# Will this change to a Trainium2 kernel pass its check?

The kernel runs 3 model parts in a row (stable3, qwenmoe, mobilellm) on the 8 cores of one Trainium2 chip. It is written with Tile and Bass and kept as a source tree under src/, which a build step joins into one file. The check builds it, runs it in the instruction-level simulator with the race detector on, and compares the outputs with a reference. The source before the change passes.

## The change

~~~diff
--- a/src/common/arena.py
+++ b/src/common/arena.py
@@ -14,7 +14,7 @@
     "ss_row": ([1, 48], F32), "ss_all": ([8, 48], F32), "h4a": ([128, 8, 48], BF16), "h4b": ([128, 48], BF16), "rdiag": ([48, 48], F32),
     "r4": ([128, 48], F32), "gate4": ([128, 144], F32), "up4": ([128, 144], F32), "silu4": ([128, 144], F32), "hid4": ([128, 3, 48], BF16),
     "part4": ([48, 1152], BF16), "got4": ([48, 8, 144], BF16), "y2": ([48, 144], BF16), "out2": ([48, 1152], BF16),
-    "got1": ([96, 2048], BF16), "ht2": ([128, 8, 192], BF16), "gotf": ([48, 8, 144], BF16), "gq": ([48, 1922], BF16),
+    "probe": ([128, 2], BF16), "probe_all": ([128, 8, 2], BF16), "got1": ([96, 2048], BF16), "ht2": ([128, 8, 192], BF16), "gotf": ([48, 8, 144], BF16), "gq": ([48, 1922], BF16),
     "out0": ([96, 2560], BF16), "out1": ([96, 2048], BF16),
 }
 ZONES = {
--- a/src/common/exchange.py
+++ b/src/common/exchange.py
@@ -3,6 +3,7 @@
 from concourse.replica_groups import get_cc_xor_peer_info
 from src.common.kit import CORES, F32
 LANDINGS = {
+    "probe": ("probe_all",),
     "y0 parts": ("got1",), "h2": ("ht2",), "y0 rows": ("out0",), "y1 parts": ("gotf",), "qkv parts": ("gq",), "mix": ("mt_all",),
     "h4": ("h4a", "h4b", "ss_all"), "mlp parts": ("got4",), "row parts": ("got_a", "got_o"), "y2 rows": ("out2",), "rest rows": ("out0", "out1"),
 }
@@ -18,11 +19,15 @@
     def __exit__(self, *what):
         return self.opened.__exit__(*what)
     def at(self, name):
+        self.name = name
         self.came, self.tensors = self.sem[name], [self.mem[t] for t in LANDINGS[name]]
         return self
     def broadcast(self, dst, src, **pattern):
         return self.cc.remote_dma_broadcast_einops(dst, src, remote_sem=self.came, **pattern)
     def expect(self, count):
+        if self.name in ("probe", "y0 parts", "h2", "y1 parts", "qkv parts", "mix", "h4", "mlp parts", "row parts"):
+            self.cc.wait_inc(self.came, count, block_collective=True, acquire=[t[:] for t in self.tensors])
+            return
         self.cc.wait_inc(self.came, count, acquire=[t[:] for t in self.tensors])
     def rows_to_owners(self, *pairs):
         n = 0
--- a/src/schedule.py
+++ b/src/schedule.py
@@ -26,11 +26,13 @@
     with mem.stack, tc.manual_schedule(engines={EngineType.Pool, EngineType.SP}), Exchange(kit) as x:
         kit.stream = Stream(kit, loads(ins))
         consts.embed(kit)
+        kit.nc.gpsimd.memset(mem["probe"][:], 0.0)
+        x.at("probe").slots_to_all(mem["probe_all"], mem["probe"])
         first_layer(kit, mem, x)
         second_layer(kit, mem, x)
         third_layer(kit, mem, x)
 def first_layer(kit, mem, x):
-    stable3.run(kit, "qw_gate11")
+    stable3.run(kit, "qw_up11")
     x.at("y0 parts").rows_to_owners((mem["got1"], mem["part1"]))
 def second_layer(kit, mem, x):
     vectors.spread(kit)
~~~

## Review

The diff adds a probe broadcast, switches most waits to block_collective=True and moves the stable3.run label. What do the whole of the exchange class and its wait calls look like in src/common/exchange.py?

~~~text
$ cat -n src/common/exchange.py | sed -n '1,80p'
1	import concourse.bass as bass
2	from concourse.engine_type import EngineType
3	from concourse.replica_groups import get_cc_xor_peer_info
4	from src.common.kit import CORES, F32
5	LANDINGS = {
6	    "y0 parts": ("got1",), "h2": ("ht2",), "y0 rows": ("out0",), "y1 parts": ("gotf",), "qkv parts": ("gq",), "mix": ("mt_all",),
7	    "h4": ("h4a", "h4b", "ss_all"), "mlp parts": ("got4",), "row parts": ("got_a", "got_o"), "y2 rows": ("out2",), "rest rows": ("out0", "out1"),
8	}
9	class Exchange:
10	    def __init__(self, kit):
11	        self.kit, self.mem = kit, kit.mem
12	        names = dict.fromkeys(t for ts in LANDINGS.values() for t in ts)
13	        self.opened = kit.tc.collective(replica_groups=[list(range(CORES))], shared_outs=[kit.mem[t][:] for t in names], sems=len(LANDINGS))
14	    def __enter__(self):
15	        self.cc = self.opened.__enter__()
16	        self.sem = dict(zip(LANDINGS, self.cc.sems))
17	        return self
18	    def __exit__(self, *what):
19	        return self.opened.__exit__(*what)
20	    def at(self, name):
21	        self.came, self.tensors = self.sem[name], [self.mem[t] for t in LANDINGS[name]]
22	        return self
23	    def broadcast(self, dst, src, **pattern):
24	        return self.cc.remote_dma_broadcast_einops(dst, src, remote_sem=self.came, **pattern)
25	    def expect(self, count):
26	        self.cc.wait_inc(self.came, count, acquire=[t[:] for t in self.tensors])
27	    def rows_to_owners(self, *pairs):
28	        n = 0
29	        for dst, src in pairs:
30	            for half in range(2):
31	                rows = slice(48 * half, 48 * half + 48)
32	                n += self.broadcast(dst[rows, :], src[rows, :], rearrange="R (S t) n -> S (R t) n", sizes={"t": 6})
33	        self.expect(n)
34	    def features_to_owners(self, dst, src, width):
35	        self.expect(self.broadcast(dst[:], src[0:48, :], rearrange="R q (S n) -> S q R n", sizes={"n": width}))
36	    def sequences_to_owners(self, dst, src):
37	        self.expect(self.broadcast(dst[:].bitcast(F32), src[:].bitcast(F32), rearrange="R (S t) n -> S (R t) n", sizes={"t": 6}))
38	    def slots_to_all(self, dst, src):
39	        flat = src[:] if len(src.shape) == 2 else src[:].rearrange("p k t -> p (k t)")
40	        self.expect(self.broadcast(dst[:], flat, repeat="R p f -> S p R f"))
41	    def mine_to_all(self, slots, stack, pay, row, rows):
42	        n = self.broadcast(slots[:], pay[:, 0, :], repeat="R p f -> S p R f")
43	        n += self.broadcast(stack[:], pay[:16, 1, :], repeat="R q f -> S (R q) f")
44	        n += self.broadcast(rows[:], row[:], repeat="R o f -> S (R o) f")
45	        self.expect(n)
46	    def to_rank0(self, pieces):
47	        for arm in self.kit.tc.SwitchCoreId([EngineType.Pool], n=128):
48	            rank = arm.logical % CORES
49	            peer = get_cc_xor_peer_info(arm.logical, rank, node_id_4=arm.node_id_4)
50	            to = {"rid": peer.peer_routing_id, "pnc": peer.peer_pid, "write_sem": self.came.sem}
51	            moves = [([bass.Src(src)], [bass.Dst(place(rank), **to)]) for place, src in pieces]
52	            self.cc.remote_dma_fused([bass.RemoteDMATransfer(pieces=moves, dma_engine_mask=peer.peer_dma_mask)])
53	            if rank == 0:
54	                come = [get_cc_xor_peer_info(arm.logical + r, r, node_id_4=arm.node_id_4).peer_dma_mask for r in range(CORES)]
55	                self.expect(sum(bin(m).count("1") for m in come))
56	def row_pieces(out, src, blocks, width, first=0):
57	    def place(half, n):
58	        return lambda r: out[48 * half + 6 * r:48 * half + 6 * r + 6, first + width * n:first + width * n + width]
59	    return [(place(half, n), src[32 * n + 6 * half:32 * n + 6 * half + 6, 0:width]) for n in range(blocks) for half in range(2)]
~~~

The lines show that every wait goes through expect at lines 25 to 26, with the whole landing tiles acquired, and that the semaphore count follows the length of LANDINGS. What do the libraries define for block_collective, wait_inc and the sems of a collective, and in which files?

~~~text
$ grep -rnE 'block_collective|def wait_inc|def collective\b|remote_dma_broadcast_einops' lib/concourse
(library or docs, not printed)
~~~

The preceding search placed the body of wait_inc at lines 727 to 806 of lib/concourse/tile.py. How does the blocking wait differ from the default one in ordering later sends?

~~~text
$ cat -n lib/concourse/tile.py | sed -n '680,759p'
(library or docs, not printed)
~~~

The same search showed data_deps_only set from block_collective at line 802 of lib/concourse/tile.py. What does the rest of wait_inc do with that flag?

~~~text
$ cat -n lib/concourse/tile.py | sed -n '760,839p'
(library or docs, not printed)
~~~

The diff changes the top of src/schedule.py. In what order do the layers, exchanges and stream calls run, and what precedes the added probe?

~~~text
$ cat -n src/schedule.py | sed -n '1,64p'
1	from concourse.engine_type import EngineType
2	from src.common import consts, outputs, vectors
3	from src.common.arena import Arena
4	from src.common.exchange import Exchange, row_pieces
5	from src.common.kit import Kit
6	from src.common.lines import Line
7	from src.common.stream import Stream
8	from src.mobilellm import attend, finish, keys, mlp, out, project
9	from src.mobilellm import config as mobilellm_config
10	from src.mobilellm.config import MINE
11	from src.qwenmoe import config as qwenmoe_config
12	from src.qwenmoe import head
13	from src.qwenmoe import layer as qwenmoe
14	from src.stable3 import config as stable3_config
15	from src.stable3 import layer as stable3
16	from src.stable3 import rest as stable3_rest
17	def loads(ins):
18	    b = qwenmoe_config.loads_down(ins, "b", qwenmoe_config.B)
19	    return (stable3_config.loads(ins) + qwenmoe_config.loads_in(ins) + qwenmoe_config.loads_down(ins, "a", qwenmoe_config.A)
20	            + mobilellm_config.loads_project(ins) + mobilellm_config.loads_past(ins, "k") + mobilellm_config.loads_past(ins, "v")
21	            + b[:2] + mobilellm_config.loads_out(ins) + b[2:] + mobilellm_config.loads_mlp(ins) + stable3_rest.loads(ins))
22	def run(tc, ins, outs):
23	    kit = Kit(tc, ins, outs)
24	    mem = kit.mem = Arena(kit.nc)
25	    kit.lines = {name: Line(tc, name) for name in ("xin", "tab", "vin", "small", "place", "pe", "act", "dve", "pool")}
26	    with mem.stack, tc.manual_schedule(engines={EngineType.Pool, EngineType.SP}), Exchange(kit) as x:
27	        kit.stream = Stream(kit, loads(ins))
28	        consts.embed(kit)
29	        first_layer(kit, mem, x)
30	        second_layer(kit, mem, x)
31	        third_layer(kit, mem, x)
32	def first_layer(kit, mem, x):
33	    stable3.run(kit, "qw_gate11")
34	    x.at("y0 parts").rows_to_owners((mem["got1"], mem["part1"]))
35	def second_layer(kit, mem, x):
36	    vectors.spread(kit)
37	    head.run(kit)
38	    x.at("h2").slots_to_all(mem["ht2"], mem["h2t"])
39	    qwenmoe.run(kit, "mo_k")
40	    x.at("y1 parts").features_to_owners(mem["gotf"], mem["part_a"], MINE)
41	def third_layer(kit, mem, x):
42	    nc, outs = kit.nc, kit.outs
43	    project.run(kit, "qw_down_b1")
44	    x.at("qkv parts").sequences_to_owners(mem["gq"], mem["pq"])
45	    x.at("y0 rows").to_rank0(row_pieces(mem["out0"], mem["y0"], 4, 512))
46	    keys.run(kit)
47	    attend.run(kit, "mo_up")
48	    x.at("mix").slots_to_all(mem["mt_all"], mem["mt"])
49	    qwenmoe.rest_begin(kit)
50	    out.run(kit, "mo_down")
51	    x.at("h4").mine_to_all(mem["h4a"], mem["h4b"], mem["pay"], mem["ss_row"], mem["ss_all"])
52	    qwenmoe.rest_end(kit)
53	    mlp.run(kit, "st_rest")
54	    x.at("mlp parts").features_to_owners(mem["got4"], mem["part4"], MINE)
55	    stable3_rest.run(kit)
56	    x.at("row parts").rows_to_owners((mem["got_a"], mem["part_a"]), (mem["got_o"], mem["part_o"]))
57	    finish.run(kit)
58	    x.at("y2 rows").to_rank0([(lambda r: mem["out2"][:, MINE * r:MINE * r + MINE], mem["y2"][:])])
59	    nc.sync.dma_start(out=outs[2][:, :], in_=mem["out2"][:])
60	    outputs.rows(kit)
61	    x.at("rest rows").to_rank0(row_pieces(mem["out1"], mem["y1a"], 3, 384) + row_pieces(mem["out1"], mem["y1b"], 2, 448, 1152)
62	                               + row_pieces(mem["out0"], mem["y0r"], 1, 512, 2048))
63	    nc.sync.dma_start(out=outs[0][:, :], in_=mem["out0"][:])
64	    nc.sync.dma_start(out=outs[1][:, :], in_=mem["out1"][:])
~~~

The exchange class uses kit.mem tiles whose placement is not yet seen, and the diff adds probe and probe_all in src/common/arena.py. How are tiles placed, and which zones and overlaps does the file set?

~~~text
$ cat -n src/common/arena.py | sed -n '1,57p'
1	from contextlib import ExitStack
2	from src.common.consts import WIDTH
3	from src.common.kit import BF16, F32
4	FIXED = {
5	    "tab32": ([128, WIDTH], F32), "tab16": ([128, WIDTH], BF16), "place": ([128, 4, 96], BF16), "minus_half": ([128, 12], F32),
6	    "stat": ([128, 64], F32), "x_all": ([96, 2560], BF16), "vec_in": ([10, 512], BF16), "rows": ([4, 864], BF16), "gates_in": ([96, 3], BF16), "vec1f": ([128, 2, 20], F32),
7	    "hid1": ([128, 7, 96], BF16), "y0": ([128, 512], BF16), "gain2": ([128, 512], BF16), "gates": ([128, 3, 96], F32),
8	    "hid2": ([128, 12, 96], BF16), "part_a": ([96, 1152], BF16), "part_o": ([96, 1408], BF16),
9	    "got_a": ([96, 1152], BF16), "got_o": ([96, 1408], BF16), "y1a": ([96, 384], BF16), "y1b": ([64, 448], BF16), "y0r": ([32, 512], BF16),
10	    "xt": ([128, 2, 48], BF16), "xg": ([128, 2, 48], BF16), "sq3": ([128, 2, 48], F32), "ga": ([128, 2], F32), "turn": ([128, 128], BF16),
11	    "gm": ([128, 2], F32), "qk": ([128, 384], BF16), "v_new": ([32, 384], BF16), "qt": ([128, 3, 4, 6], BF16),
12	    "p": ([108, 193], F32), "pb": ([108, 193], BF16), "pt": ([96, 2, 108], BF16), "dg": ([108, 108], BF16), "pn": ([6, 108], BF16),
13	    "mt": ([128, 9, 6], BF16), "mt_all": ([128, 8, 54], BF16), "x2": ([128, 2, 48], F32), "sq4": ([128, 2, 48], F32), "pay": ([128, 2, 48], BF16),
14	    "ss_row": ([1, 48], F32), "ss_all": ([8, 48], F32), "h4a": ([128, 8, 48], BF16), "h4b": ([128, 48], BF16), "rdiag": ([48, 48], F32),
15	    "r4": ([128, 48], F32), "gate4": ([128, 144], F32), "up4": ([128, 144], F32), "silu4": ([128, 144], F32), "hid4": ([128, 3, 48], BF16),
16	    "part4": ([48, 1152], BF16), "got4": ([48, 8, 144], BF16), "y2": ([48, 144], BF16), "out2": ([48, 1152], BF16),
17	    "got1": ([96, 2048], BF16), "ht2": ([128, 8, 192], BF16), "gotf": ([48, 8, 144], BF16), "gq": ([48, 1922], BF16),
18	    "out0": ([96, 2560], BF16), "out1": ([96, 2048], BF16),
19	}
20	ZONES = {
21	    "low": {
22	        "z1": (0, [96, 2560], BF16), "ht1": (5120, [128, 20, 96], BF16), "silu1": (8960, [128, 672], F32), "part1": (11648, [96, 2048], BF16),
23	        "kt": (0, [128, 18, 194], BF16), "sparse": (7008, [128, 18 * 134], BF16), "pq": (11840, [48, 1922], BF16), 
24	    },
25	    "high": {
26	        "h2": (0, [128, 512], BF16), "h2t": (1024, [128, 16, 12], BF16), "turn_parts": (1408, [128, 2, 128], F32), "sq2": (2432, [128, 512], F32),
27	        "place32": (4480, [128, 4, 96], F32),
28	        "silu2": (0, [128, 2, 288], F32), "tmp2": (2304, [128, 288], F32),
29	    },
30	}
31	RING = 112 * 1024
32	def size_of(shape, dtype):
33	    n = 4 if dtype == F32 else 2
34	    for d in shape[1:]:
35	        n *= d
36	    return -(-n // 32) * 32
37	class Arena:
38	    def __init__(self, nc):
39	        self.nc, self.stack, self.t = nc, ExitStack(), {}
40	        self.start = -(-nc.sbuf_base // 32) * 32
41	        at = 0
42	        for name, (shape, dtype) in FIXED.items():
43	            self.put(name, shape, dtype, at)
44	            at += size_of(shape, dtype)
45	        for uses in ZONES.values():
46	            for name, (offset, shape, dtype) in uses.items():
47	                self.put(name, shape, dtype, at + offset)
48	            at += max(offset + size_of(shape, dtype) for offset, shape, dtype in uses.values())
49	        self.ring_at = at
50	        self.total = at + RING
51	        self.fence = self.stack.enter_context(nc.sbuf_tensor("arena", [128, self.total // 2], BF16))
52	        self.bank = [self.stack.enter_context(nc.psum_tensor(f"bank{i}", [128, 512], F32)) for i in range(8)]
53	    def put(self, name, shape, dtype, at):
54	        self.t[name] = self.nc.alloc_sbuf_tensor_at(name, shape, dtype, offset=self.start + at)
55	        return self.t[name]
56	    def __getitem__(self, name):
57	        return self.t[name]
~~~

Line 7 of src/schedule.py imports Stream from src/common/stream.py; the schedule change passes the label qw_up11 instead of qw_gate11 to stable3.run. How does the stream issue loads and which slots do they take?

~~~text
$ cat -n src/common/stream.py | sed -n '1,70p'
1	from dataclasses import dataclass, field
2	from src.common.arena import RING, size_of
3	from src.common.kit import BF16
4	from src.common.lines import Line
5	SEMS = 16
6	@dataclass
7	class Load:
8	    name: str
9	    shape: list
10	    pieces: object
11	    tensor: object = None
12	    ready: int = 0
13	    line: object = None
14	    after: int = -1
15	    dmas: list = field(default_factory=list)
16	class Stream:
17	    def __init__(self, kit, loads):
18	        self.kit, self.loads, self.issued, self.released = kit, loads, 0, 0
19	        self.by_name = {ld.name: ld for ld in loads}
20	        self.lines = [Line(kit.tc, f"load{i}") for i in range(SEMS)]
21	        for line in self.lines:
22	            kit.lines[line.name] = line
23	        self.freed = kit.lines["freed"] = Line(kit.tc, "freed")
24	        self.plan()
25	    def plan(self):
26	        at, spans, counts = 0, [], [0] * SEMS
27	        for i, ld in enumerate(self.loads):
28	            n = size_of(ld.shape, BF16)
29	            if at + n > RING:
30	                at = 0
31	            ld.tensor = self.kit.mem.put(f"w{i}", ld.shape, BF16, self.kit.mem.ring_at + at)
32	            over = [k for k, (a, b) in enumerate(spans) if a < at + n and at < b]
33	            ld.after = max([i - SEMS] + over)
34	            spans.append((at, at + n))
35	            at += n
36	            ld.line, ld.dmas = self.lines[i % SEMS], ld.pieces(ld.tensor)
37	            counts[i % SEMS] += 16 * len(ld.dmas)
38	            ld.ready = counts[i % SEMS]
39	        for i in range(1, len(self.loads)):
40	            self.loads[i].after = max(self.loads[i].after, self.loads[i - 1].after)
41	    def issue(self, upto, hold=None):
42	        sync = self.kit.nc.sync
43	        if hold:
44	            hold[0].wait(sync, hold[1])
45	        last = self.loads.index(self.by_name[upto])
46	        while self.issued <= last:
47	            ld = self.loads[self.issued]
48	            if ld.after >= 0:
49	                self.freed.wait(sync, ld.after + 1)
50	            for dst, src in ld.dmas:
51	                count = ld.line.inc(sync.dma_start(out=dst, in_=src), 16)
52	            assert count == ld.ready
53	            self.issued += 1
54	    def wait(self, engine, name):
55	        ld = self.by_name[name]
56	        ld.line.wait(engine, ld.ready)
57	        return ld.tensor
58	    def free(self, inst, name):
59	        assert self.loads[self.released].name == name, (name, self.loads[self.released].name)
60	        self.released += 1
61	        self.freed.inc(inst)
62	    def count_of(self, name):
63	        return self.loads.index(self.by_name[name]) + 1
64	    def begin(self):
65	        self.first = self.released, self.issued
66	    def ends(self, sec):
67	        for i in range(self.first[0], self.released):
68	            sec.ends(self.freed, i + 1, self.loads[i].tensor)
69	        for ld in self.loads[max(self.released, self.first[1]):self.issued]:
70	            sec.ends(ld.line, ld.ready, ld.tensor)
~~~

Line 15 of src/schedule.py imports src/stable3/layer.py, which holds the stable3 layer called with the changed label. What does its run function do with the label, and which loads are issued before the first exchange?

~~~text
$ cat -n src/stable3/layer.py | sed -n '1,35p'
1	from src.common import vectors
2	from src.common.consts import WIDTH
3	from src.common.lines import section
4	from src.stable3 import down, gate_up, norm
5	def run(kit, upto):
6	    nc, mem, lines = kit.nc, kit.mem, kit.lines
7	    with section(kit, "stable3") as sec:
8	        kit.x_ready = lines["xin"].inc(nc.sync.dma_start(out=mem["x_all"][:], in_=kit.ins["stable3_x"][:, :]), 16)
9	        lines["tab"].inc(nc.sync.dma_start(out=mem["tab32"][:], in_=kit.table[:, 0:WIDTH]), 16)
10	        for i, name in enumerate(("stable3_g_m", "stable3_b_m")):
11	            src = kit.ins[name].rearrange("(c f) -> c f", c=5)
12	            lines["vin"].inc(nc.scalar.dma_start(out=mem["vec_in"][5 * i:5 * i + 5, :], in_=src), 16)
13	        pool = lines["pool"]
14	        pool.wait(nc.gpsimd, pool.inc(nc.gpsimd.memset(mem["minus_half"][:], -0.5)))
15	        kit.stream.issue("st_down3")
16	        std = norm.stats(kit)
17	        vectors.load(kit)
18	        for name in ("out0", "out1", "out2"):
19	            sec.ends(pool, pool.inc(nc.gpsimd.memset(mem[name][:], 0.0)), mem[name])
20	        vec = norm.gains(kit)
21	        ready = norm.flip(kit, std, vec)
22	        up_done = gate_up.matmuls(kit, ready)
23	        down.seed(kit)
24	        hid = gate_up.hidden(kit, up_done)
25	        done = down.matmuls(kit, hid)
26	        down.store(kit, done)
27	        kit.stream.issue(upto)
28	        for line in (lines["act"], lines["dve"]):
29	            for name in ("x_all", "stat", "z1", "ht1", "silu1", "hid1", "part1", "tab16", "tab32", "vec_in", "vec1f", "minus_half"):
30	                sec.ends(line, line.total, mem[name])
31	            for b in range(8):
32	                sec.ends(line, line.total, mem.bank[b])
33	        for name in ("rows", "gates_in"):
34	            sec.ends(lines["small"], lines["small"].total, mem[name])
35	        sec.ends(lines["place"], 16, mem["place32"])
~~~

Lines 41 to 52 of src/common/stream.py make SP wait for freed before each load whose after is 0 or more, and line 27 of src/stable3/layer.py issues inside a section. Hazards to weigh: an SP queue cycle from qw_up11, ring capacity, a Pool cycle from executing waits, the size of the probe and the twelfth semaphore. How large are the stable3 loads?

~~~text
$ cat -n src/stable3/config.py | sed -n '1,23p'
1	from src.common.stream import Load
2	D, F = 2560, 864
3	CHUNKS, J = 5, 4
4	TILES = CHUNKS * J
5	HID = [128] * 6 + [96]
6	GATE, UP = (0, 1), (2, 3)
7	FLIP = (4, 5, 6, 7)
8	VEC = 0
9	DOWN = (4, 5, 6, 7)
10	MAIN = 2048
11	PER_LOAD = 2
12	def loads(ins):
13	    out = []
14	    for c in range(CHUNKS):
15	        for name in ("gate", "up"):
16	            w = ins[f"stable3_w_{name}"].rearrange("(c p j) n -> c p (j n)", p=128, j=J)[c]
17	            out.append(Load(f"st_{name}{c}", [128, J * F], lambda t, w=w: [(t[:], w)]))
18	    wd = ins["stable3_w_down"]
19	    for d in range(3):
20	        src = wd[256 * d:256 * d + 256, 0:MAIN].rearrange("(k p) n -> p k n", p=128)
21	        out.append(Load(f"st_down{d}", [128, PER_LOAD, MAIN], lambda t, src=src: [(t[:], src)]))
22	    out.append(Load("st_down3", [96, 1, MAIN], lambda t: [(t[:, 0, :], wd[768:864, 0:MAIN])]))
23	    return out
~~~

The hazard on the SP queue turns on the load sizes and on the load order, which src/schedule.py sets in lines 17 to 21. What are the qwenmoe loads, their shapes and the order of qw_gate and qw_up?

~~~text
$ cat -n src/qwenmoe/config.py | sed -n '1,31p'
1	from src.common.stream import Load
2	D, F = 2048, 352
3	EXPERTS = 4
4	J = 4
5	TILES = 16
6	HID = [128, 128, 96]
7	GATE, UP = (0, 2), (1, 3)
8	HALVES = 2
9	A = [(0, 384), (384, 384), (768, 384)]
10	B = [(1152, 448), (1600, 448)]
11	DOWN_A, DOWN_B = (4, 5, 6), (5, 6)
12	def matrix(ins, name, e):
13	    return ins[f"qwenmoe_w_{name}"][e] if e < 3 else ins[f"qwenmoe_w_s{name[0]}"]
14	def loads_in(ins):
15	    out = []
16	    for e in range(EXPERTS):
17	        for name in ("gate", "up"):
18	            w = matrix(ins, name, e).rearrange("(c p j) n -> p c (j n)", p=128, j=J)
19	            for h in range(HALVES):
20	                src = w[:, 2 * h:2 * h + 2]
21	                out.append(Load(f"qw_{name}{e}{h}", [128, 2, J * F], lambda t, src=src: [(t[:], src)]))
22	    return out
23	def loads_down(ins, part, cols):
24	    first, end = cols[0][0], cols[-1][0] + cols[-1][1]
25	    out = []
26	    for e in range(EXPERTS):
27	        w = matrix(ins, "down", e)[:, first:end]
28	        main, tail = w[0:256].rearrange("(k p) n -> p k n", p=128), w[256:352]
29	        out.append(Load(f"qw_down_{part}{e}", [128, 3, end - first],
30	                        lambda t, main=main, tail=tail: [(t[:, 0:2, :], main), (t[:96, 2, :], tail)]))
31	    return out
~~~

The tables show load sizes of 6912, 8192, 4096 and 5632 bytes: the ring fills exactly at qw_up00 (3 x 5632 after 97792), and qw_up11, index 21, gets offsets 22528 to 28160 and waits on load 5. The total at line 50 of src/common/arena.py needs a limit. Where do the documentation pages state the SBUF bytes per partition, the least transfer size of a remote broadcast, and the number of collective semaphores?

~~~text
$ grep -rnE 'remote_dma_broadcast_einops|bytes per partition|block_collective|per partition.*(KiB|KB)|collective_sem' docs
(library or docs, not printed)
~~~

docs/trainium-docs/memories/01-sbuf.md line 14 gives the physical SRAM of trn2 as 224 KiB a partition, and the lines found by this search gave no slot limit. The FIXED tiles of src/common/arena.py lines 4 to 19 sum to 74624 bytes; zones add 15744 and 6016, ring 114688, so 211072, plus 64 = 211136. For the SP queue, line 4 of src/stable3/layer.py imports gate_up, and line 22 runs its matmuls. In which order are st_gate and st_up loads released, and does any release wait for something issued after qw_up11?

~~~text
$ cat -n src/stable3/gate_up.py | sed -n '1,44p'
1	from src.common.kit import ACT, ALU
2	from src.stable3.config import CHUNKS, GATE, HID, J, TILES, UP
3	def spot(mem, banks, m):
4	    return mem.bank[banks[m // 4]][:HID[m], 96 * (m % 4):96 * (m % 4) + 96]
5	def matmuls(kit, ht_ready):
6	    nc, mem, pe, stream = kit.nc, kit.mem, kit.lines["pe"], kit.stream
7	    up_done = []
8	    for c in range(CHUNKS):
9	        for name, banks in (("gate", GATE), ("up", UP)):
10	            load = f"st_{name}{c}"
11	            w = stream.wait(nc.tensor, load)
12	            if name == "gate":
13	                line, count = ht_ready[c]
14	                line.wait(nc.tensor, count)
15	            last = c == CHUNKS - 1
16	            pairs = [(j, m) for m in range(7) for j in range(J)] if last else [(j, m) for j in range(J) for m in range(7)]
17	            for i, (j, m) in enumerate(pairs):
18	                k = J * c + j
19	                at = 864 * j + 128 * m
20	                mm = nc.tensor.matmul(spot(mem, banks, m), lhsT=w[:, at:at + HID[m]], rhs=mem["ht1"][:, k, :],
21	                                      start=k == 0 and m % 4 == 0, stop=k == TILES - 1, skip_group_check=True)
22	                if i == len(pairs) - 1:
23	                    stream.free(mm, load)
24	                elif last and name == "up" and j == J - 1:
25	                    up_done.append(pe.inc(mm))
26	    return up_done
27	def hidden(kit, up_done):
28	    nc, mem = kit.nc, kit.mem
29	    act, dve, pe, freed = kit.lines["act"], kit.lines["dve"], kit.lines["pe"], kit.lines["freed"]
30	    s, hid = mem["silu1"], mem["hid1"]
31	    freed.wait(nc.scalar, kit.stream.count_of("st_gate4"))
32	    out = []
33	    for rows, tiles in ((128, (0, 4)), (128, (4, 6)), (96, (6, 7))):
34	        a, b = tiles
35	        bank, cols = a // 4, slice(96 * (a % 4), 96 * (a % 4) + 96 * (b - a))
36	        silu = act.inc(nc.scalar.activation(out=s[:rows, 96 * a:96 * b], in_=mem.bank[GATE[bank]][:rows, cols], func=ACT.Silu))
37	        act.wait(nc.vector, silu)
38	        if b == 4:
39	            pe.wait(nc.vector, up_done[3])
40	        else:
41	            freed.wait(nc.vector, kit.stream.count_of("st_up4"))
42	        dst = hid[:rows, a:b, :].rearrange("p m t -> p (m t)")
43	        out.append(dve.inc(nc.vector.tensor_tensor(out=dst, in0=s[:rows, 96 * a:96 * b], in1=mem.bank[UP[bank]][:rows, cols], op=ALU.mult)))
44	    return [out[0]] * 4 + [out[1]] * 2 + [out[2]]
~~~

The lines showed st_gate and st_up loads released by matmuls that wait on loads and ht_ready, not on qw_up11. Does the changed kernel pass, with the SBUF limit, the slot limit and the probe's row size left open?

## Verdict

1. The change adds a probe broadcast before stable3, makes nine waits execute on Pool, and issues two more loads, qw_up10 and qw_up11, in stable3.
2. Ring: stable3 loads take 10 x 6912 + 3 x 8192 + 4096 = 97792 bytes and three qw loads of 5632 fill 114688. qw_up01 wraps to 0, so index 21 lies at 22528 to 28160, over loads 3 and 4. Index minus 16 gives after = 5. stream.py line 49 waits for six releases; gate_up.py line 23 makes them in the same section, ahead of anything that needs load 21. This closes the SP cycle and the overwrite. Load 5 is also released before load 21 raises their common line.
3. Pool: exchange.py sends before it waits, in the same order on each core. The to_rank0 waits stay unexecuted. No later send belongs to an awaited set. Each landing keeps its own semaphore, so the counts do not mix.
4. The out0 memset on rank 0 still precedes the Pool pow in src/qwenmoe/head.py, for which its h2 send waits through VectorE, and peers now execute waits, the one for h2 among them, before y0 rows. The order is kept.
5. Memory: 74624 + 15744 + 6016 + 114688 = 211072, plus 64 = 211136 bytes, below 224 KiB. The usable end was not read, so this is open, as are the slot limit for twelve and the encoding of 4 bytes a row. These are the heaviest risks; each is likely harmless.

Forecast: passes.

## The check

~~~text
tile_stack_stable3_qwenmoe_mobilellm.py: 29 modules, 1281 lines
Relative error of output 0 in the simulator: 3.066e-03
Relative error of output 1 in the simulator: 4.716e-03
Relative error of output 2 in the simulator: 6.292e-03
1 passed
~~~

## What the pass rests on

The check passed with relative errors of 3.066e-03, 4.716e-03 and 6.292e-03, so the open size and slot limits did not fire. The next candidate is the order of all sends before the executing wait in mine_to_all. What do the libraries say of the increment of each broadcast?

~~~text
$ grep -rnE 'remote_sem_inc\(|broadcast_remote_sem_inc|broadcast_local_sem_inc' lib/concourse
(library or docs, not printed)
~~~

Those lines gave no number for the increment: lib/concourse/tile.py line 1009 returns it for each trigger. The patch therefore counts in terms of the two earlier sends. Does an executing h4 wait placed ahead of the last of its three sends stop the cores, and at the build or in the run?

The order of sends before the wait is likely one thing that the executing waits rest on. In mine_to_all the h4 wait follows all three broadcasts of its set. The patch keeps all three and puts the wait, for the two earlier increments and half as much again, ahead of the third. That count is more than the first two sends can bring, and on each core the third send stands behind the wait on Pool. With block_collective=True all cores should then wait for one another without end.

~~~diff
--- a/src/common/exchange.py
+++ b/src/common/exchange.py
@@ -46,8 +46,8 @@
     def mine_to_all(self, slots, stack, pay, row, rows):
         n = self.broadcast(slots[:], pay[:, 0, :], repeat="R p f -> S p R f")
         n += self.broadcast(stack[:], pay[:16, 1, :], repeat="R q f -> S (R q) f")
-        n += self.broadcast(rows[:], row[:], repeat="R o f -> S (R o) f")
-        self.expect(n)
+        self.expect(n + n // 2)
+        self.broadcast(rows[:], row[:], repeat="R o f -> S (R o) f")
     def to_rank0(self, pieces):
         for arm in self.kit.tc.SwitchCoreId([EngineType.Pool], n=128):
             rank = arm.logical % CORES
~~~

Deadlock, likely in the run on all 8 cores: Pool waits for the semaphore of h4 at two thirds of its count, while the third broadcast is never issued. The build likely succeeds.

~~~text
tile_stack_stable3_qwenmoe_mobilellm.py: 29 modules, 1281 lines
E   concourse.bass_interp.DeadlockException: Deadlock detected!
Core 3 deadlocked waiting for Sem117 (collective_7_88), sem=32 is_ge 48 in I-4214
Core 3 deadlocked waiting for Sem106 (pe), sem=50 is_ge 52 in I-2019
Core 3 deadlocked waiting for Sem143 (DMAHOSTGEN3_88), sem=32 is_ge 48 in I-4218
Core 3 deadlocked waiting for Sem106 (pe), sem=50 is_ge 51 in I-2010
Core 3 deadlocked waiting for Sem108 (dve), sem=53 is_ge 57 in I-2085
(cores stuck: [0, 1, 2, 3, 4, 5, 6, 7]; every core's waits and its program are in check.log)
1 failed
~~~

## Why

In src/common/exchange.py, mine_to_all issues its three h4 broadcasts and then calls expect, which the change turns into an executing Pool wait; this version passed. In the broken version expect counted half as much again as the first two broadcasts bring, and the third stood behind that wait. All eight cores stuck in the run, and core 3 reported collective_7_88 at 32, waiting for 48. No run put a non-executing wait in that place, and none isolates the probe, the eight other executing waits, the two extra loads or the memory sizes. In the source before the change and in the changed version that passed, the h4 wait followed all three h4 broadcasts; with an executing wait that counted past the first two and stood ahead of the third, the run deadlocked.

Read before the verdict: src/common/exchange.py:1-80, lib/concourse/tile.py:680-759, lib/concourse/tile.py:760-839, src/schedule.py:1-64, src/common/arena.py:1-57, src/common/stream.py:1-70, src/stable3/layer.py:1-35, src/stable3/config.py:1-23, src/qwenmoe/config.py:1-31, src/stable3/gate_up.py:1-44.
